# Will this change to a Trainium2 kernel pass its check?

The kernel runs 3 model parts in a row (internlm, longf, tinymoe) on the 8 cores of one Trainium2 chip. It is written with Tile and Bass and kept as a source tree under src/, which a build step joins into one file. The check builds it, runs it in the instruction-level simulator with the race detector on, and compares the outputs with a reference. The source before the change passes.

## The change

~~~diff
--- a/src/longf/plan.py
+++ b/src/longf/plan.py
@@ -1,8 +1,9 @@
 from src.common import stream
 from src.common.arena import C, R1, R2
+from src.common.routes import SIXTEEN
 from src.common.types import BF, F32
 from src.internlm.config import LOADS as BEFORE
-from src.longf.config import BIG_DOWN, BIG_O, BIG_UP, HALF, LOAD_QKV
+from src.longf.config import BIG_DOWN, BIG_O, BIG_UP, HALF, HEADS, LOAD_QKV
 PLACES = {
     "q": (R2, (128, 2, 256), BF), "kk": (R2 + 1024, (128, 2, 384), BF), "vv": (R2 + 2560, (128, 3, 192), BF),
     "lx": (R2 + 3712, (128, 2, 2, 3, 128), BF), "lown": (R2 + 8320, (128, 2, 3, 64), BF), "lmix": (R2 + 9088, (64, 3, 256), BF),
@@ -43,5 +44,5 @@
 def load_up(k):
     load_big(k, BIG_UP, k.t.wu, "w_up", [(k.s.lk, 2), (k.s.lq, 2)])
 def load_down(k):
-    load_big(k, BIG_DOWN, k.t.wd, "w_down", [(k.s.lo, 1)])
+    load_big(k, BIG_DOWN, k.t.wd, "w_down", [(k.s.x3s, SIXTEEN * 4 * HEADS)])
 
--- a/src/schedule.py
+++ b/src/schedule.py
@@ -53,6 +53,7 @@
     attend.mix_pe(k, 7)
     attend.turn_pe(k, 8)
     attend.turn_pe(k, 9)
+    warm.pe(k, 3, 3)
     attend.mix_pe(k, 8)
     attend.mix_pe(k, 9)
     output.begin_pe(k, 0)
@@ -77,9 +78,9 @@
         attend.turned_act(k, u)
         attend.turned_act(k, u + 1)
     attend.exp_act(k, 6)
+    heads.act(k, 4)
+    project.value_act(k, 4)
     attend.exp_act(k, 7)
-    project.value_act(k, 4)
-    heads.act(k, 4)
     attend.turned_act(k, 6)
     attend.turned_act(k, 7)
     attend.exp_act(k, 8)
@@ -217,7 +218,7 @@
     scatter.pool(k)
 def mlp_sp(k):
     lplan.load_down(k)
-    mplan.load_pieces(k, 2, 5)
+    mplan.load_pieces(k, 2, 7)
     enter.sent_sp(k)
 def mlp_pe(k):
     gates.pe(k)
@@ -275,7 +276,7 @@
     parts.pool(k, 1)
     enter.pool(k)
 def experts_sp(k):
-    mplan.load_pieces(k, 5, 15)
+    mplan.load_pieces(k, 7, 15)
 def experts_pe(k):
     for e in range(5):
         experts.pe(k, "gate", e)
--- a/src/tinymoe/plan.py
+++ b/src/tinymoe/plan.py
@@ -1,7 +1,9 @@
 from src.common import stream
 from src.common.arena import R1, R2, R4, SLOTS
+from src.common.routes import SIXTEEN
 from src.common.types import BF, F32
 from src.internlm.config import TILES
+from src.longf.config import HEADS, MATES
 from src.tinymoe.config import BIG_PIECES, CHUNKS, LOAD_GATES, PIECES, WIDTH
 PLACES = {
     "h": (R1 + 41600, (128, 3, 12, 32), BF), "y2": (R2 + 28288, (96, 1536), BF), "part": (R2 + 3712, (96, 1536), F32),
@@ -14,19 +16,21 @@
 LOCAL = "gp gq rq xs hp hw mg mu sl sb hd dw yy pd pa su".split()
 REMOTE = ["x5r", "x6r", "x7r"]
 SENT = ["x5s", "x6s", "x7s"]
-EARLY = 5
+EARLY = 7
 def room(k, j):
     s = k.s
     if j == 0:
         return [(s.tx, 2 * TILES), (s.sq, 3 * TILES), (s.acc, TILES)]
     if j == 1:
         return [(s.lk, 2), (s.lq, 2)]
-    if j < 4:
-        return [(s.oo, 3), (s.up, 1)]
-    if j == 4:
-        return [(s.zz, 1)]
+    if j == 2:
+        return [(s.x3s, SIXTEEN * 4 * HEADS)]
+    if j < 5:
+        return [(s.oo, 3), (s.x4s, SIXTEEN * MATES)]
+    if j < 7:
+        return [(s.lo, 1), (s.up, 3), (s.dn, 2), (s.x4s, SIXTEEN * 3 * MATES)]
     if j < 9:
-        return [(s.oo, 3), (s.lo, 1), (s.up, 3), (s.dn, 2)]
+        return []
     return [(s.mg, 1), (s.mu, 1), (s.mg, 2), (s.mu, 2), (s.dw, 1), (s.mg, 3)][j - 9 : j - 8]
 def load_small(k):
     stream.small(k.nc, k.ring, LOAD_GATES, [(k.t.gt, k.ins["tinymoe_gates"][:]), (k.t.gm, k.ins["tinymoe_g_m"].rearrange("(p c) -> p c", c=CHUNKS))])
~~~

## Review

The change alters waits in src/longf/plan.py and src/tinymoe/plan.py and orders in src/schedule.py. What does the whole of src/tinymoe/plan.py hold for places, semaphores and pieces?

~~~text
$ cat -n src/tinymoe/plan.py | sed -n '1,75p'
1	from src.common import stream
2	from src.common.arena import R1, R2, R4, SLOTS
3	from src.common.types import BF, F32
4	from src.internlm.config import TILES
5	from src.tinymoe.config import BIG_PIECES, CHUNKS, LOAD_GATES, PIECES, WIDTH
6	PLACES = {
7	    "h": (R1 + 41600, (128, 3, 12, 32), BF), "y2": (R2 + 28288, (96, 1536), BF), "part": (R2 + 3712, (96, 1536), F32),
8	    "sg": (R2 + 19072, (128, 2, 4, 96), F32), "hid3": (R2 + 12928, (128, 2, 4, 96), BF), "s1": (R2 + 35200, (96, 4, 192), F32),
9	    "got": (R4, (96, 8, 192), F32), "gm": (R4 + 6400, (128, 12), BF), "gt": (R4 + 6432, (96, 5), BF),
10	    "gtf": (R4 + 6464, (96, 5), F32), "gb": (R4 + 6496, (128, 5, 96), F32), "xn": (R4 + 8416, (128, 384), BF), "hown": (R4 + 9184, (128, 12, 32), BF),
11	    "tb": (R4 + 9952, (96, 192), BF), "diag": (R2 + 3712, (96, 5, 96), BF),
12	    **{f"piece{j}": (SLOTS[j % len(SLOTS)], (128, 4, 1536) if kind == "down" else (128, 12, 512), BF) for j, (kind, _) in enumerate(PIECES)},
13	}
14	LOCAL = "gp gq rq xs hp hw mg mu sl sb hd dw yy pd pa su".split()
15	REMOTE = ["x5r", "x6r", "x7r"]
16	SENT = ["x5s", "x6s", "x7s"]
17	EARLY = 5
18	def room(k, j):
19	    s = k.s
20	    if j == 0:
21	        return [(s.tx, 2 * TILES), (s.sq, 3 * TILES), (s.acc, TILES)]
22	    if j == 1:
23	        return [(s.lk, 2), (s.lq, 2)]
24	    if j < 4:
25	        return [(s.oo, 3), (s.up, 1)]
26	    if j == 4:
27	        return [(s.zz, 1)]
28	    if j < 9:
29	        return [(s.oo, 3), (s.lo, 1), (s.up, 3), (s.dn, 2)]
30	    return [(s.mg, 1), (s.mu, 1), (s.mg, 2), (s.mu, 2), (s.dw, 1), (s.mg, 3)][j - 9 : j - 8]
31	def load_small(k):
32	    stream.small(k.nc, k.ring, LOAD_GATES, [(k.t.gt, k.ins["tinymoe_gates"][:]), (k.t.gm, k.ins["tinymoe_g_m"].rearrange("(p c) -> p c", c=CHUNKS))])
33	def load_pieces(k, lo, hi):
34	    for j in range(lo, hi):
35	        kind, e = PIECES[j]
36	        dst, src = getattr(k.t, f"piece{j}"), k.ins["tinymoe_w_" + kind][e]
37	        if kind == "down":
38	            src = src.rearrange("(f p) n -> p f n", p=128)
39	            if j < EARLY:
40	                parts = [(dst[:, :, lo : lo + 512], src[:, :, lo : lo + 512]) for lo in range(0, WIDTH, 512)]
41	            else:
42	                parts = [(dst[:, f], src[:, f]) for f in (slice(0, 2), slice(2, 3), slice(3, 4))]
43	        else:
44	            src = src.rearrange("(p c) n -> p c n", c=CHUNKS)
45	            of = lambda ap, c: ap.rearrange("p (a b) n -> p b a n", b=3)[:, c] if j < EARLY else ap[:, 4 * c : 4 * c + 4]
46	            parts = [(of(dst, c), of(src, c)) for c in range(3)]
47	        stream.large(k.nc, k.big, BIG_PIECES[j], [(parts, room(k, j))])
~~~

That file places each piece in SLOTS taken modulo its length and shows room() as the waits for the pieces, with EARLY also choosing how a piece is split. Where do SLOTS, R1, R2 and R4 lie in src/common/arena.py?

~~~text
$ cat -n src/common/arena.py | sed -n '1,60p'
1	from src.common.types import BF, F32
2	CONST = 16512
3	R1 = CONST + 2880
4	R2 = R1 + 43904
5	R4 = R2 + 41504
6	A = R4 + 10336
7	PIECE = 12288
8	B = A + 3 * PIECE
9	C = B + 37888
10	assert C + 3 * PIECE <= 229344
11	SLOTS = [zone + n * PIECE for zone in (A, B, C) for n in range(3)]
12	BANKS = {
13	    0: "x transposed (chunks 0..7); internlm output, blocks 0..2; scores of longf unit 12; longf output and down; expert sum",
14	    1: "x transposed (chunks 8..15); q/k transposed of tiles 3, 4; weights of unit 9; scores of longf unit 13; internlm output, blocks 3..7; longf down; expert sum",
15	    2: "q/k/v, even tiles; scores of unit 9; longf k of tile 1; weights of odd longf units; longf up; y0 turned back; expert sum",
16	    3: "q/k/v, odd tiles; scores of unit 9; longf q/v of tile 1; mix of odd longf units; longf up; y0 of tile 0 turned back; gate, even",
17	    4: "q/k transposed of tiles 0..2, weights of a unit transposed; x1 transposed; norms; up, even",
18	    5: "scores, even units (unit 8 takes 5 and 6); longf k of tile 0; longf up; gate, odd",
19	    6: "scores, odd units; longf q/v of tile 0; longf down; up, odd",
20	    7: "mix of a unit; gates of the expert layer; longf down; selected rows",
21	}
22	class Places:
23	    def __init__(self, tensors):
24	        self.tensors, self.used = tensors, set()
25	    def __getattr__(self, name):
26	        self.used.add(name)
27	        return self.tensors[name]
28	def place(nc, places):
29	    return Places({n: nc.alloc_sbuf_tensor_at(n, list(shape), dtype, offset=at)[:] for n, (at, shape, dtype) in places.items()})
30	def banks(nc):
31	    every = nc.alloc_psum_tensor("banks", [128, 8, 512], F32)
32	    return [every[:, b] for b in range(8)], [every[:, b].bitcast(BF) for b in range(8)], every[:]
~~~

The arena read gave three SLOTS in each of zones A, B and C of 12288 bytes each. Which lines of src/ name PLACES, SLOTS, or offsets in zones A, B and C?

~~~text
$ grep -rnE 'PLACES|SLOTS|\b[ABC] ?\+|\(([ABC]),|import .*\b[ABC]\b|zone' src
src/tinymoe/plan.py:2:from src.common.arena import R1, R2, R4, SLOTS
src/tinymoe/plan.py:6:PLACES = {
src/tinymoe/plan.py:12:    **{f"piece{j}": (SLOTS[j % len(SLOTS)], (128, 4, 1536) if kind == "down" else (128, 12, 512), BF) for j, (kind, _) in enumerate(PIECES)},
src/main.py:33:    k.t = arena.place(nc, {**consts.PLACES, **internlm.PLACES, **longf.PLACES, **tinymoe.PLACES})
src/internlm/plan.py:2:from src.common.arena import A, B, R1, R4
src/internlm/plan.py:6:PLACES = {
src/internlm/plan.py:14:    "x": (A, (128, 5, 2048), BF), "wq": (A + 20480, (128, 16, 256), BF), "wk": (A + 28672, (128, 16, 128), BF), "wv": (A + 32768, (128, 16, 128), BF),
src/internlm/plan.py:15:    "wo": (B, (128, 16, 1024), BF), "mixT": (B + 32768, (128, 8, 2, 160), BF),
src/common/arena.py:8:B = A + 3 * PIECE
src/common/arena.py:9:C = B + 37888
src/common/arena.py:10:assert C + 3 * PIECE <= 229344
src/common/arena.py:11:SLOTS = [zone + n * PIECE for zone in (A, B, C) for n in range(3)]
src/common/consts.py:7:PLACES = {
src/longf/plan.py:2:from src.common.arena import C, R1, R2
src/longf/plan.py:6:PLACES = {
src/longf/plan.py:15:    "wq2": (C, (128, 6, 192), BF), "wk2": (C + 2304, (128, 6, 192), BF), "wv2": (C + 4608, (128, 6, 192), BF), "wo2": (C + 6912, (128, 6, 768), BF),
src/longf/plan.py:16:    "wu": (C + 16128, (128, 6, 768), BF), "wd": (C + 25344, (128, 6, 768), BF), "y1": (R2 + 22144, (128, 8, 384), BF),
~~~

Pieces 3 to 5 lie over wo and mixT in zone B, pieces 6 to 8 over wq2, wk2, wv2, wo2, wu and wd in zone C. What order of calls does src/schedule.py give in its first 80 lines?

~~~text
$ cat -n src/schedule.py | sed -n '1,80p'
1	from src.common import consts, warm
2	from src.internlm import attend, deliver, gather, heads, norm, output, plan, project, turn
3	from src.longf import attend as lattend
4	from src.longf import finish, handover, mlp, parts, scatter
5	from src.longf import output as loutput
6	from src.longf import plan as lplan
7	from src.longf import project as lproject
8	from src.tinymoe import down, enter, experts, gates, reduce
9	from src.tinymoe import plan as mplan
10	def attention_sp(k):
11	    plan.load(k)
12	    lplan.load_heads(k)
13	    plan.load_output(k)
14	    lplan.load_output(k)
15	    lplan.load_small(k)
16	    mplan.load_small(k)
17	    mplan.load_pieces(k, 0, 1)
18	    k.here = k.nc.sync.partition_id() == 0
19	def attention_pe(k):
20	    turn.pe(k, 0)
21	    turn.pe(k, 1)
22	    project.pe(k, 0, 0, 16)
23	    project.pe(k, 1, 0, 8)
24	    turn.pe(k, 2)
25	    project.pe(k, 1, 8, 16)
26	    for i in range(2, 5):
27	        u = 2 * (i - 2)
28	        project.pe(k, i, 0, 3)
29	        if u:
30	            attend.mix_pe(k, u - 1)
31	        heads.pe(k, i - 2)
32	        project.pe(k, i, 3, 8)
33	        attend.scores_pe(k, u)
34	        attend.scores_pe(k, u + 1)
35	        if i < 4:
36	            turn.pe(k, i + 1)
37	        project.pe(k, i, 8, 12)
38	        if i == 4:
39	            heads.pe(k, 3)
40	        attend.turn_pe(k, u)
41	        project.pe(k, i, 12, 16)
42	        attend.mix_pe(k, u)
43	        attend.turn_pe(k, u + 1)
44	    attend.scores_pe(k, 6)
45	    attend.scores_pe(k, 7)
46	    attend.mix_pe(k, 5)
47	    heads.pe(k, 4)
48	    attend.turn_pe(k, 6)
49	    attend.scores_pe(k, 8)
50	    attend.scores_pe(k, 9)
51	    attend.mix_pe(k, 6)
52	    attend.turn_pe(k, 7)
53	    attend.mix_pe(k, 7)
54	    attend.turn_pe(k, 8)
55	    attend.turn_pe(k, 9)
56	    attend.mix_pe(k, 8)
57	    attend.mix_pe(k, 9)
58	    output.begin_pe(k, 0)
59	    for b in range(3):
60	        output.block_pe(k, 0, b)
61	def attention_act(k):
62	    k.nc.scalar.preload_act_table_set("natural_log_exp_and_others")
63	    norm.act(k, 0)
64	    norm.act(k, 1)
65	    norm.act(k, 2)
66	    project.value_act(k, 0)
67	    for i in range(2, 5):
68	        u = 2 * (i - 2)
69	        heads.act(k, i - 2)
70	        project.value_act(k, i - 1)
71	        if i < 4:
72	            norm.act(k, i + 1)
73	        attend.exp_act(k, u)
74	        attend.exp_act(k, u + 1)
75	        if i == 4:
76	            heads.act(k, 3)
77	        attend.turned_act(k, u)
78	        attend.turned_act(k, u + 1)
79	    attend.exp_act(k, 6)
80	    attend.exp_act(k, 7)
~~~

Which lines in src/ name the semaphores x3s and x4s that the change now waits on, or SENT, SIXTEEN, MATES or HEADS?

~~~text
$ grep -rnE 'x3s|x4s|\bSENT\b|SIXTEEN|\bMATES\b|\bHEADS\b' src
src/tinymoe/reduce.py:2:from src.common.routes import CORES, EIGHT, IDS, SIXTEEN, order, rank, to_any
src/tinymoe/reduce.py:4:from src.longf.config import HEADS
src/tinymoe/reduce.py:8:        k.nc.vector.wait_ge(k.s.x3s, SIXTEEN * 4 * HEADS)
src/tinymoe/reduce.py:12:    k.nc.scalar.wait_ge(k.s.x3s, SIXTEEN * 4 * HEADS)
src/tinymoe/plan.py:16:SENT = ["x5s", "x6s", "x7s"]
src/main.py:37:    sems |= {n: tc.alloc_semaphore(n) for n in internlm.LOCAL + longf.LOCAL + tinymoe.LOCAL + internlm.SENT + longf.SENT + tinymoe.SENT}
src/internlm/plan.py:19:SENT = ["x1s", "y0s"]
src/common/routes.py:6:EIGHT, SIXTEEN = 8, 16
src/longf/parts.py:2:from src.common.routes import IDS, SIXTEEN, order, rank, to_near
src/longf/parts.py:4:from src.longf.config import HALF, MATES
src/longf/parts.py:19:            for h in range(2 if peer % MATES // 2 == tile else 0):
src/longf/parts.py:20:                send(g, to_near(arm, peer), t.got2[64 * h : 64 * h + 64, me % MATES], t.part2[rows, tile, HALF * h : HALF * h + HALF], s.x4b, s.x4s)
src/longf/parts.py:23:    dve.wait_ge(k.s.x4b, SIXTEEN * 2 * MATES)
src/longf/handover.py:2:from src.common.routes import IDS, SIXTEEN, order, rank, to_any, to_near
src/longf/handover.py:26:    k.nc.gpsimd.wait_ge(k.s.x2s, SIXTEEN * (4 + 2 * 3))
src/longf/config.py:2:WIDTH, HEADS, HEAD = 768, 3, 64
src/longf/config.py:5:MATES = 4
src/longf/output.py:3:from src.common.routes import SIXTEEN
src/longf/output.py:5:from src.longf.config import BIG_O, CHUNKS, FIRST_UNIT, HALF, HEADS, LOAD_BO, LOAD_VEC, OWNERS, UNITS
src/longf/output.py:12:    pe.wait_ge(s.x2o, SIXTEEN * 3 * OWNERS)
src/longf/output.py:19:    pe.wait_ge(s.x3r, SIXTEEN * 4 * HEADS)
src/longf/layer.py:96:    recv, sent = tc.alloc_semaphore("x3r", fresh=True), tc.alloc_semaphore("x3s")
src/longf/mlp.py:2:from src.common.routes import IDS, SIXTEEN, order, rank, to_near
src/longf/mlp.py:5:from src.longf.config import BIG_DOWN, BIG_UP, CHUNKS, FIRST_UNIT, HALF, HIDDEN, LOAD_BDOWN, LOAD_BUP, MATES, UNITS
src/longf/mlp.py:23:            send(g, to_near(arm, peer), t.xg[:, me % MATES].rearrange("p c h t -> p (c h t)"), t.x1T.rearrange("p c h t -> p (c h t)"), s.x4r, s.x4s)
src/longf/mlp.py:35:        pe.wait_ge(s.x4r, SIXTEEN * MATES)
src/longf/project.py:1:from src.common.routes import SIXTEEN
src/longf/project.py:19:    pe.wait_ge(getattr(s, f"x2r{l}"), SIXTEEN * OWNERS)
src/longf/plan.py:20:SENT = ["x2s", "x2hs", "x3s", "x4s", "y1cs", "y1s"]
src/longf/finish.py:3:from src.common.routes import CORES, EIGHT, IDS, SIXTEEN, order, rank, to_any
src/longf/finish.py:4:from src.longf.config import HEADS, MATES
src/longf/finish.py:7:    g.wait_ge(s.x4s, SIXTEEN * 3 * MATES)
src/longf/finish.py:31:    sp.wait_ge(s.x3s, SIXTEEN * 4 * HEADS)
src/longf/attend.py:4:from src.longf.config import FIRST_UNIT, HEADS
src/longf/attend.py:6:    t, h = divmod(u - FIRST_UNIT, HEADS)
src/longf/attend.py:16:    if u == FIRST_UNIT + HEADS:
src/longf/scatter.py:3:from src.longf.config import FIRST_UNIT, HEADS, LOCAL_TOKEN, UNITS
src/longf/scatter.py:11:            for h in range(HEADS):
src/longf/scatter.py:12:                head = HEADS * (me % 4) + h
src/longf/scatter.py:13:                send(g, to_near(arm, peer), t.mixo[64 * (head % 2) : 64 * (head % 2) + 64, head // 2], t.lmix[:, h, lo : lo + 64], s.x3r, s.x3s)
~~~

The grep showed x4s raised by src/longf/mlp.py line 23 and src/longf/parts.py line 20, so a wait at SIXTEEN * MATES may be met by either. How does stream.large in src/common/stream.py apply its credits: on which engine, with what waits, and does it limit the number of loads in flight?

~~~text
$ cat -n src/common/stream.py | sed -n '1,60p'
1	RING, BIG, PARTS = 16, 4, 3
2	def semaphores(tc):
3	    return [tc.alloc_semaphore(f"ring{n}") for n in range(RING)], [tc.alloc_semaphore(f"big{n}") for n in range(BIG)]
4	def small(nc, ring, first, loads):
5	    for j, (dst, src) in enumerate(loads, first):
6	        if j >= RING:
7	            nc.sync.wait_ge(ring[j % RING], 16 * (j // RING))
8	        nc.sync.dma_start(dst, src).then_inc(ring[j % RING], 16)
9	def large(nc, big, first, loads):
10	    for j, (parts, credits) in enumerate(loads, first):
11	        assert len(parts) == PARTS
12	        if j >= BIG:
13	            nc.sync.wait_ge(big[j % BIG], 16 * PARTS * (j // BIG))
14	        for sem, value in credits:
15	            nc.sync.wait_ge(sem, value)
16	        for dst, src in parts:
17	            nc.sync.dma_start(dst, src).then_inc(big[j % BIG], 16)
~~~

stream.large waits on the sync engine for its big slot and its credits. Hazards: that semaphore race, x3s, the overwrites in zones A, B and C, and engine order. On src/longf/mlp.py, what does share_pool wait for before its sends, and which lines raise up and dn?

~~~text
$ cat -n src/longf/mlp.py | sed -n '1,75p'
1	from src.common.exchange import send
2	from src.common.routes import IDS, SIXTEEN, order, rank, to_near
3	from src.common.stream import BIG, PARTS, RING
4	from src.common.types import ACT
5	from src.longf.config import BIG_DOWN, BIG_UP, CHUNKS, FIRST_UNIT, HALF, HIDDEN, LOAD_BDOWN, LOAD_BUP, MATES, UNITS
6	ROWS = (2, 3, 5)
7	def turn_pe(k):
8	    pe, s = k.nc.tensor, k.s
9	    pe.wait_ge(s.te, FIRST_UNIT + UNITS)
10	    pe.wait_ge(s.xb, 1)
11	    for c in range(3):
12	        last = pe.transpose(k.bank16[4][:, 128 * c : 128 * c + 128], k.t.x1b[:, 128 * c : 128 * c + 128], k.t.ident)
13	    last.then_inc(s.xt, 1)
14	def turned_dve(k):
15	    k.nc.vector.wait_ge(k.s.xt, 1)
16	    k.nc.vector.tensor_copy(k.t.x1T.rearrange("p c h t -> p (c h t)"), k.bank16[4][:, 0:HALF]).then_inc(k.s.xv, 1)
17	def share_pool(k):
18	    g, t, s = k.nc.gpsimd, k.t, k.s
19	    g.wait_ge(s.xv, 1)
20	    for arm in g.switch_core_id(n=IDS):
21	        me = rank(arm)
22	        for peer in order(me)[::2]:
23	            send(g, to_near(arm, peer), t.xg[:, me % MATES].rearrange("p c h t -> p (c h t)"), t.x1T.rearrange("p c h t -> p (c h t)"), s.x4r, s.x4s)
24	def up_pe(k, q):
25	    pe, t, s, acc = k.nc.tensor, k.t, k.s, k.bank[ROWS[q]]
26	    if q == 0:
27	        pe.wait_ge(k.ring[LOAD_BUP % RING], 16 * (LOAD_BUP // RING + 1))
28	        pe.wait_ge(k.big[BIG_UP % BIG], 16 * PARTS * (BIG_UP // BIG + 1))
29	        pe.wait_ge(s.me, FIRST_UNIT + UNITS)
30	    for f in range(2):
31	        lo = 128 * (2 * q + f)
32	        ones = t.ones[0:1, :].unsqueeze(1).to_broadcast([1, 2, 128])
33	        pe.matmul(acc[:, 256 * f : 256 * f + 256], t.rows[0:1, lo : lo + 128], ones, start=f == 0, stop=False, skip_group_check=True)
34	    if q == 0:
35	        pe.wait_ge(s.x4r, SIXTEEN * MATES)
36	    for f in range(2):
37	        lo = 128 * (2 * q + f)
38	        for c in range(CHUNKS):
39	            last = pe.matmul(acc[:, 256 * f : 256 * f + 256], t.wu[:, c, lo : lo + 128], t.xg[:, :, c % 3, c // 3], start=False, stop=c == CHUNKS - 1, skip_group_check=True)
40	    last.then_inc(s.up, 1)
41	def gelu_act(k, q):
42	    k.nc.scalar.wait_ge(k.s.up, q + 1)
43	    k.nc.scalar.activation(k.t.hid[:, 2 * q : 2 * q + 2].rearrange("p f t -> p (f t)"), k.bank[ROWS[q]], ACT.Gelu_apprx_tanh).then_inc(k.s.ge, 1)
44	def output_of(k, tile):
45	    return k.every[:, 6 * tile : 6 * tile + 2].rearrange("p b n -> p (b n)")[:, 0:768]
46	def down_pe(k, tile, q):
47	    pe, t, s, y = k.nc.tensor, k.t, k.s, output_of(k, tile)
48	    parts = ((0, 512), (512, 768))
49	    if q == 0:
50	        if tile == 0:
51	            pe.wait_ge(s.xf, 1)
52	            pe.wait_ge(s.ys, 4)
53	            pe.wait_ge(s.gp, 3)
54	            pe.wait_ge(k.ring[LOAD_BDOWN % RING], 16 * (LOAD_BDOWN // RING + 1))
55	            pe.wait_ge(k.big[BIG_DOWN % BIG], 16 * PARTS * (BIG_DOWN // BIG + 1))
56	        for lo, hi in parts:
57	            pe.matmul(y[:, lo:hi], t.quarter[32:33, :], t.rows[32:33, lo:hi], start=True, stop=False, skip_group_check=True)
58	    pe.wait_ge(s.ge, q + 1)
59	    for f in (2 * q, 2 * q + 1):
60	        for lo, hi in parts:
61	            last = pe.matmul(y[:, lo:hi], t.hid[:, f, 128 * tile : 128 * tile + 128], t.wd[:, f, lo:hi], start=False, stop=f == HIDDEN - 1, skip_group_check=True)
62	    if q == 2:
63	        last.then_inc(s.dn, 1)
~~~

What do the parts.pool sends at src/longf/parts.py line 20 wait for, and could they raise x4s before the shares of the same core have finished?

~~~text
$ cat -n src/longf/parts.py | sed -n '1,50p'
1	from src.common.exchange import send
2	from src.common.routes import IDS, SIXTEEN, order, rank, to_near
3	from src.common.types import ALU
4	from src.longf.config import HALF, MATES
5	from src.longf.mlp import output_of
6	def copy_dve(k):
7	    k.nc.vector.wait_ge(k.s.dn, 1)
8	    k.nc.vector.tensor_copy(k.t.part2[:, 0], output_of(k, 0)).then_inc(k.s.dc, 1)
9	def copy_act(k):
10	    k.nc.scalar.wait_ge(k.s.dn, 2)
11	    k.nc.scalar.copy(k.t.part2[:, 1], output_of(k, 1)).then_inc(k.s.dd, 1)
12	def pool(k, tile):
13	    g, t, s = k.nc.gpsimd, k.t, k.s
14	    g.wait_ge(s.dd if tile else s.dc, 1)
15	    for arm in g.switch_core_id(n=IDS):
16	        me = rank(arm)
17	        for peer in order(me)[::2]:
18	            rows = slice(64 * (peer % 2), 64 * (peer % 2) + 64)
19	            for h in range(2 if peer % MATES // 2 == tile else 0):
20	                send(g, to_near(arm, peer), t.got2[64 * h : 64 * h + 64, me % MATES], t.part2[rows, tile, HALF * h : HALF * h + HALF], s.x4b, s.x4s)
21	def add_dve(k):
22	    dve, t, zz = k.nc.vector, k.t, k.s.zz
23	    dve.wait_ge(k.s.x4b, SIXTEEN * 2 * MATES)
24	    dve.tensor_tensor(t.sum2, t.got2[:, 0:2], t.got2[:, 2:4], ALU.add).then_inc(zz, 1)
25	    dve.wait_ge(k.s.xf, 1)
26	    dve.wait_ge(zz, 1)
27	    dve.tensor_tensor(t.x1, t.x1, t.sum2[:, 0], ALU.add).then_inc(zz, 1)
28	    dve.wait_ge(zz, 2)
29	    dve.tensor_tensor(t.x1, t.x1, t.sum2[:, 1], ALU.add).then_inc(zz, 1)
~~~

Lines 23 of src/longf/mlp.py and 20 of src/longf/parts.py both raise x4s; parts.pool waits for dc or dd, not for x4s, so the shares' local counts have no wait ahead of it there. In src/longf/finish.py, which waits close x4s and x3s before the change, and what does the sync engine do at line 31?

~~~text
$ cat -n src/longf/finish.py | sed -n '1,60p'
1	from src.common import layernorm
2	from src.common.exchange import send, signal
3	from src.common.routes import CORES, EIGHT, IDS, SIXTEEN, order, rank, to_any
4	from src.longf.config import HEADS, MATES
5	def ready_pool(k):
6	    g, s = k.nc.gpsimd, k.s
7	    g.wait_ge(s.x4s, SIXTEEN * 3 * MATES)
8	    for arm in g.switch_core_id(n=IDS):
9	        for peer in order(0) if rank(arm) == 0 else ():
10	            signal(g, arm, peer, s.y1c, s.y1cs)
11	def pe(k):
12	    layernorm.pair_pe(k, 1)
13	def dve(k):
14	    dve, t, s = k.nc.vector, k.t, k.s
15	    dve.wait_ge(s.zz, 3)
16	    layernorm.stats_dve(k, 1, t.x1)
17	    layernorm.spread_dve(k, 1)
18	    layernorm.centre_dve(k, t.x1, t.vec[:, 2])
19	    layernorm.scale_dve(k, 1, 2, t.y1b, t.vec[:, 3]).then_inc(s.yb, 1)
20	def act(k):
21	    layernorm.deviation_act(k, 1)
22	def pool(k):
23	    g = k.nc.gpsimd
24	    g.wait_ge(k.s.yb, 1)
25	    g.wait_ge(k.s.y1c, 1)
26	    for arm in g.switch_core_id(n=IDS):
27	        send(g, to_any(arm, 0), k.t.y1[:, rank(arm)], k.t.y1b, k.s.y1r, k.s.y1s)
28	def arrived_sp(k):
29	    sp, s = k.nc.sync, k.s
30	    sp.wait_ge(s.x2hs, EIGHT * 3)
31	    sp.wait_ge(s.x3s, SIXTEEN * 4 * HEADS)
32	    sp.wait_ge(s.y1s, EIGHT)
33	    for arm in sp.switch_core_id(n=IDS):
34	        if rank(arm) == 0:
35	            sp.wait_ge(s.y1cs, CORES)
36	            sp.wait_ge(s.y1r, EIGHT * CORES)
37	    sp.clobber_nop([sp.lower_ap(k.t.y1)])
38	    sp.nop().then_inc(s.y1d, 1)
~~~

arrived_sp waits for x3s in full, ready_pool for x4s in full. The open hazards are the x4s wait at a partial count, the overwrites, the split at EARLY and engine order. For the pieces, which counts of big do the experts functions in src/tinymoe/experts.py wait for, and does EARLY enter?

~~~text
$ cat -n src/tinymoe/experts.py | sed -n '1,60p'
1	from src.common.routes import EIGHT
2	from src.common.stream import BIG, PARTS
3	from src.common.types import ACT, ALU
4	from src.tinymoe.config import BIG_PIECES, BLOCKS, CHUNKS, PIECES, SOURCES, TOKENS
5	BANK = {"gate": (3, 5), "up": (4, 6)}
6	def rows(k, kind, e):
7	    return k.bank[BANK[kind][e % 2]][:, 0 : BLOCKS * TOKENS]
8	def pe(k, kind, e):
9	    pe, t, s, j = k.nc.tensor, k.t, k.s, PIECES.index((kind, e))
10	    if j == 0:
11	        pe.wait_ge(s.x5r, EIGHT * SOURCES)
12	        pe.wait_ge(s.ge, 3)
13	        pe.wait_ge(s.nv, 2)
14	    if e >= 2:
15	        pe.wait_ge(s.sl if kind == "gate" else s.hd, e - 1)
16	    pe.wait_ge(k.big[BIG_PIECES[j] % BIG], 16 * PARTS * (BIG_PIECES[j] // BIG + 1))
17	    w, acc = getattr(t, f"piece{j}"), rows(k, kind, e)
18	    for f in range(BLOCKS):
19	        for c in range(CHUNKS):
20	            last = pe.matmul(acc[:, TOKENS * f : TOKENS * f + TOKENS], w[:, c, 128 * f : 128 * f + 128], t.h[:, :, c], start=c == 0, stop=c == CHUNKS - 1, skip_group_check=True)
21	    last.then_inc(s.mg if kind == "gate" else s.mu, 1)
22	def silu_act(k, e):
23	    a, s = k.nc.scalar, k.s
24	    if e >= 2:
25	        a.wait_ge(s.hd, e - 1)
26	    a.wait_ge(s.mg, e + 1)
27	    a.activation(k.t.sg[:, e % 2].rearrange("p f t -> p (f t)"), rows(k, "gate", e), ACT.Silu).then_inc(s.sl, 1)
28	def hidden_dve(k, e):
29	    dve, t, s = k.nc.vector, k.t, k.s
30	    dve.wait_ge(s.sl, e + 1)
31	    gate = t.gb[:, e].unsqueeze(1).to_broadcast([128, BLOCKS, TOKENS])
32	    dve.tensor_tensor(t.sg[:, e % 2], t.sg[:, e % 2], gate, ALU.mult).then_inc(s.sb, 1)
33	    if e >= 2:
34	        dve.wait_ge(s.dw, e - 1)
35	    dve.wait_ge(s.sb, e + 1)
36	    dve.wait_ge(s.mu, e + 1)
37	    up = rows(k, "up", e).rearrange("p (f t) -> p f t", f=BLOCKS)
38	    dve.tensor_tensor(t.hid3[:, e % 2], t.sg[:, e % 2], up, ALU.mult).then_inc(s.hd, 1)
~~~

experts.pe waits for the whole count of a piece's big slot at line 16, so the split changes nothing there. For pieces 2 and 6, what do src/longf/output.py lines 1 to 40 read on the tensor engine, where does lo rise, and what precedes it?

~~~text
$ cat -n src/longf/output.py | sed -n '1,40p'
1	from src.common import layernorm
2	from src.common.consts import PAIR
3	from src.common.routes import SIXTEEN
4	from src.common.stream import BIG, PARTS, RING
5	from src.longf.config import BIG_O, CHUNKS, FIRST_UNIT, HALF, HEADS, LOAD_BO, LOAD_VEC, OWNERS, UNITS
6	def pe(k):
7	    pe, t, s = k.nc.tensor, k.t, k.s
8	    pe.wait_ge(k.ring[LOAD_BO % RING], 16 * (LOAD_BO // RING + 1))
9	    pe.wait_ge(k.big[BIG_O % BIG], 16 * PARTS * (BIG_O // BIG + 1))
10	    pe.wait_ge(s.ex, FIRST_UNIT + UNITS)
11	    pe.wait_ge(s.con, PAIR)
12	    pe.wait_ge(s.x2o, SIXTEEN * 3 * OWNERS)
13	    y = [k.bank[0][64 * h : 64 * h + 64, 0:HALF] for h in range(2)]
14	    for h in range(2):
15	        pe.matmul(y[h], t.ones[0:1, 0:64], t.rows[0:1, 768 + HALF * h : 768 + HALF * h + HALF], start=True, stop=False, skip_group_check=True)
16	    for c in range(3):
17	        for h in range(2):
18	            pe.matmul(y[h].rearrange("t (q c) -> t c q", c=3)[:, c], t.lown[:, h, c], t.ident, start=False, stop=False, skip_group_check=True)
19	    pe.wait_ge(s.x3r, SIXTEEN * 4 * HEADS)
20	    for c in range(CHUNKS):
21	        for h in range(2):
22	            last = pe.matmul(y[h], t.mixo[:, c], t.wo2[:, c, HALF * h : HALF * h + HALF], start=False, stop=c == CHUNKS - 1, skip_group_check=True)
23	    last.then_inc(s.lo, 1)
24	def pair_pe(k):
25	    layernorm.pair_pe(k, 0)
26	def dve(k):
27	    dve, t, s, y = k.nc.vector, k.t, k.s, k.bank[0][:, 0:HALF]
28	    for j in range(LOAD_VEC - 7, LOAD_VEC + 1):
29	        dve.wait_ge(k.ring[j % RING], 16 * (j // RING + 1))
30	    dve.wait_ge(s.lo, 1)
31	    layernorm.stats_dve(k, 0, y)
32	    layernorm.spread_dve(k, 0)
33	    layernorm.centre_dve(k, y, t.vec[:, 0])
34	    layernorm.scale_dve(k, 0, 1, t.x1b, t.vec[:, 1]).then_inc(s.xb, 1)
35	def rest_dve(k):
36	    layernorm.scale_dve(k, 0, 1, k.t.x1, k.t.vec[:, 1]).then_inc(k.s.xf, 1)
37	def act(k):
38	    layernorm.deviation_act(k, 0)
~~~

src/longf/output.py reads wo2 before lo at line 23. For pieces 3 to 5 over wo and mixT, what does src/internlm/output.py read and where does it raise oo?

~~~text
$ cat -n src/internlm/output.py | sed -n '1,45p'
1	from src.common.routes import CORES, EIGHT
2	from src.common.stream import BIG, PARTS, RING
3	from src.internlm.config import BIG_O, CHUNKS, FIRST, GROUP, LOAD_XO, OWN, STEPS, TILES, UNITS, block
4	def blocks(k, n):
5	    lo, hi, bank = STEPS[n]
6	    return k.bank[bank][:, 0 : OWN * (hi - lo)].rearrange("p (b t) -> p b t", t=OWN)
7	def begin_pe(k, n):
8	    pe, t, s, y, (lo, hi, _) = k.nc.tensor, k.t, k.s, blocks(k, n), STEPS[n]
9	    if n == 0:
10	        for j in range(LOAD_XO - 3, LOAD_XO + 1):
11	            pe.wait_ge(k.ring[j % RING], 16 * (j // RING + 1))
12	        for j in BIG_O:
13	            pe.wait_ge(k.big[j % BIG], 16 * PARTS * (j // BIG + 1))
14	        pe.wait_ge(s.xe, 2 * TILES)
15	    elif n == 1:
16	        pe.wait_ge(s.ex, UNITS + 6)
17	    else:
18	        pe.wait_ge(s.ys, 3)
19	    for b in range(lo, hi):
20	        pe.matmul(y[:, b - lo, 0:FIRST], block(t.xo0, b), t.ident[0:FIRST, 0:FIRST], start=b == lo, stop=False, skip_group_check=True)
21	    for b in range(lo, hi):
22	        pe.matmul(y[:, b - lo, FIRST:OWN], block(t.xo, b), t.ident, start=False, stop=False, skip_group_check=True)
23	    if n == 0:
24	        pe.wait_ge(s.x1r0, EIGHT * CORES * GROUP)
25	        pe.wait_ge(s.x1r1, EIGHT * CORES * GROUP)
26	def block_pe(k, n, b):
27	    pe, t, y, (lo, hi, _) = k.nc.tensor, k.t, blocks(k, n), STEPS[n]
28	    for c in range(CHUNKS):
29	        last = pe.matmul(y[:, b - lo], block(t.wo[:, c], b), t.mixT[:, c // 2, c % 2], start=False, stop=c == CHUNKS - 1, skip_group_check=True)
30	    if b == hi - 1:
31	        last.then_inc(k.s.oo, 1)
32	def dve(k, n):
33	    dve, t, y, (lo, hi, _) = k.nc.vector, k.t, blocks(k, n), STEPS[n]
34	    dve.wait_ge(k.s.oo, n + 1)
35	    own = dve.tensor_copy(t.yT[:, lo:hi], y[:, :, FIRST:OWN])
36	    if n == 0:
37	        own.then_inc(k.s.ys, 1)
38	    dve.tensor_copy(t.yT0[:, lo:hi], y[:, :, 0:FIRST]).then_inc(k.s.ys, 1)
~~~

src/internlm/output.py reads wo and mixT at line 29 and raises oo at line 31.

## Verdict

1. The change moves pieces 5 and 6 into mlp_sp, waits on x3s and x4s, adds a warm and puts heads.act(4) before exp_act(7).
2. Memory: wo and mixT (zone B) remain behind oo 3; zone C remains behind lo 1, up 3, dn 2, waited for before pieces 5 and 6 and so ahead of 7 and 8 on the sync engine. wd overlaps no earlier longf tile in C. Piece 2 follows x3s at SIXTEEN * 4 * HEADS, the count arrived_sp also waits for; likely after the projections.
3. Split: experts.pe line 16 waits for whole counts.
4. Sync queue: the printed producers of up, dn and x4s wait on nothing the sync engine issues after load_down. Likely no deadlock.
5. Decisive: pieces 3 and 4 wait x4s at SIXTEEN * MATES, a partial count. mlp.py line 23 and parts.py line 20 both raise x4s; ready_pool waits only for SIXTEEN * 3 * MATES. parts.pool waits dc or dd, hence x4r arrivals, not completion of this core's own shares nor the sync engine's wait. Part sends can therefore meet the wait in place of shares. The detector's rule was not read, so a SemaphoreRace is likely, not proved.

Forecast: semaphore race.

## The check

~~~text
tile_stack_internlm_longf_tinymoe.py: 38 modules, 1502 lines
E   concourse.bass_interp.WorkerRaceCondition: Worker process crashed during simulation: 1 (exit code 1), 2 (exit code 1), 3 (exit code 1), 4 (exit code 1), 5 (exit code 1), 6 (exit code 1), 7 (exit code 1), 8 (exit code 1)
E   Worker 1 raised bass_rust.SemaphoreRace: Pool (I-14255) increments semaphore 202 from 64 to 80 and is not ordered after SP (I-13306)'s wait for it >= 64, which can be met by Pool (I-13612) (incremented it to 16), Pool (I-13613) (incremented it to 32), Pool (I-13614) (incremented it to 48), Pool (I-13615) (incremented it to 64) and also by Pool (I-13613) (incremented it to 32), Pool (I-13614) (incremented it to 48), Pool (I-13615) (incremented it to 64) and this update: on hardware the wait may pass after either.
E   (The other workers' errors are in this exception's `raised`, and on stderr.)
1 failed
~~~

## Finding the cause

The run confirmed the partial x4s wait: SP waits for 64, met by share increments or by a later Pool send from 64 to 80. Do the raised messages of the other workers in check.log name the same semaphore 202, or is there a second fault?

~~~text
$ grep -rnE 'Race|raised|Worker [0-9]' check.log
17:Worker 2 failed:
30:bass_rust.SemaphoreRace: Pool (I-14260) increments semaphore 202 from 64 to 80 and is not ordered after SP (I-13306)'s wait for it >= 64, which can be met by Pool (I-13617) (incremented it to 16), Pool (I-13618) (incremented it to 32), Pool (I-13619) (incremented it to 48), Pool (I-13620) (incremented it to 64) and 
31:Worker 3 failed:
44:bass_rust.SemaphoreRace: Pool (I-14265) increments semaphore 202 from 64 to 80 and is not ordered after SP (I-13306)'s wait for it >= 64, which can be met by Pool (I-13622) (incremented it to 16), Pool (I-13623) (incremented it to 32), Pool (I-13624) (incremented it to 48), Pool (I-13625) (incremented it to 64) and 
45:Worker 4 failed:
58:bass_rust.SemaphoreRace: Pool (I-14270) increments semaphore 202 from 64 to 80 and is not ordered after SP (I-13306)'s wait for it >= 64, which can be met by Pool (I-13627) (incremented it to 16), Pool (I-13628) (incremented it to 32), Pool (I-13629) (incremented it to 48), Pool (I-13630) (incremented it to 64) and 
59:Worker 6 failed:
72:bass_rust.SemaphoreRace: Pool (I-14250) increments semaphore 202 from 64 to 80 and is not ordered after SP (I-13306)'s wait for it >= 64, which can be met by Pool (I-13607) (incremented it to 16), Pool (I-13608) (incremented it to 32), Pool (I-13609) (incremented it to 48), Pool (I-13610) (incremented it to 64) and 
73:Worker 7 failed:
86:bass_rust.SemaphoreRace: Pool (I-14235) increments semaphore 202 from 64 to 80 and is not ordered after SP (I-13306)'s wait for it >= 64, which can be met by Pool (I-13592) (incremented it to 16), Pool (I-13593) (incremented it to 32), Pool (I-13594) (incremented it to 48), Pool (I-13595) (incremented it to 64) and 
87:Worker 1 failed:
100:bass_rust.SemaphoreRace: Pool (I-14255) increments semaphore 202 from 64 to 80 and is not ordered after SP (I-13306)'s wait for it >= 64, which can be met by Pool (I-13612) (incremented it to 16), Pool (I-13613) (incremented it to 32), Pool (I-13614) (incremented it to 48), Pool (I-13615) (incremented it to 64) and
101:Worker 5 failed:
114:bass_rust.SemaphoreRace: Pool (I-14245) increments semaphore 202 from 64 to 80 and is not ordered after SP (I-13306)'s wait for it >= 64, which can be met by Pool (I-13602) (incremented it to 16), Pool (I-13603) (incremented it to 32), Pool (I-13604) (incremented it to 48), Pool (I-13605) (incremented it to 64) and
115:Worker 8 failed:
128:bass_rust.SemaphoreRace: Pool (I-14240) increments semaphore 202 from 64 to 80 and is not ordered after SP (I-13306)'s wait for it >= 64, which can be met by Pool (I-13597) (incremented it to 16), Pool (I-13598) (incremented it to 32), Pool (I-13599) (incremented it to 48), Pool (I-13600) (incremented it to 64) and
142:E   concourse.bass_interp.WorkerRaceCondition: Worker process crashed during simulation: 1 (exit code 1), 2 (exit code 1), 3 (exit code 1), 4 (exit code 1), 5 (exit code 1), 6 (exit code 1), 7 (exit code 1), 8 (exit code 1)
[cut]
~~~

A separate local count for the part sends needs one more semaphore; how many does lib/concourse allow?

~~~text
$ grep -rnE 'def alloc_semaphore|[Oo]ut of semaphores|no (free|more) semaphores|NUM_SEMAPHORES|num_semaphores|max_semaphore' lib/concourse
(library or docs, not printed)
~~~

Which lists of names in src/ feed alloc_semaphore?

~~~text
$ grep -rnE '^(LOCAL|REMOTE|SENT) =|alloc_semaphore|\.split\(\)' src
src/tinymoe/layer.py:24:    recv, sent = tc.alloc_semaphore("x5r", fresh=True), tc.alloc_semaphore("x5s")
src/tinymoe/layer.py:68:    recv, sent = tc.alloc_semaphore("x6r", fresh=True), tc.alloc_semaphore("x6s")
src/tinymoe/layer.py:75:    recv, sent = tc.alloc_semaphore("y2r", fresh=True), tc.alloc_semaphore("y2s")
src/tinymoe/plan.py:16:LOCAL = "gp gq rq xs hp hw mg mu sl sb hd dw yy pd pa su".split()
src/tinymoe/plan.py:17:REMOTE = ["x5r", "x6r", "x7r"]
src/tinymoe/plan.py:18:SENT = ["x5s", "x6s", "x7s"]
src/main.py:36:    sems = {n: tc.alloc_semaphore(n, fresh=True) for n in internlm.REMOTE + longf.REMOTE + tinymoe.REMOTE}
src/main.py:37:    sems |= {n: tc.alloc_semaphore(n) for n in internlm.LOCAL + longf.LOCAL + tinymoe.LOCAL + internlm.SENT + longf.SENT + tinymoe.SENT}
src/main.py:38:    sems |= {n: tc.alloc_semaphore(n) for n in ("go1", "go2", "go3", "go4", "y0d", "y1d", "y2d")}
src/internlm/layer.py:90:    recv, sent = tc.alloc_semaphore("x1r", fresh=True), tc.alloc_semaphore("x1s")
src/internlm/layer.py:108:    recv, sent = tc.alloc_semaphore("y0r", fresh=True), tc.alloc_semaphore("y0s")
src/internlm/plan.py:17:LOCAL = "idl con sq tx xe acc rp ra ve kt ke sc mx ex rc nm pt te pv me oo ys nt nv".split()
src/internlm/plan.py:18:REMOTE = ["x1r0", "x1r1", "y0r"]
src/internlm/plan.py:19:SENT = ["x1s", "y0s"]
src/common/stream.py:3:    return [tc.alloc_semaphore(f"ring{n}") for n in range(RING)], [tc.alloc_semaphore(f"big{n}") for n in range(BIG)]
src/longf/layer.py:12:    recv, sent = tc.alloc_semaphore("x2r", fresh=True), tc.alloc_semaphore("x2s")
src/longf/layer.py:96:    recv, sent = tc.alloc_semaphore("x3r", fresh=True), tc.alloc_semaphore("x3s")
src/longf/layer.py:154:    recv, sent = tc.alloc_semaphore("y1r", fresh=True), tc.alloc_semaphore("y1s")
src/longf/plan.py:19:LOCAL = "bb lk lq ld la lo st pr rs ct xb xf xt xv up ge dn dc dd zz yb".split()
src/longf/plan.py:20:REMOTE = ["x2r0", "x2r1", "x2o", "x2h", "x3r", "x4r", "x4b", "y1c", "y1r"]
src/longf/plan.py:21:SENT = ["x2s", "x2hs", "x3s", "x4s", "y1cs", "y1s"]
~~~

How do the changed lines of src/tinymoe/plan.py read now?

~~~text
$ cat -n src/tinymoe/plan.py | sed -n '15,36p'
15	}
16	LOCAL = "gp gq rq xs hp hw mg mu sl sb hd dw yy pd pa su".split()
17	REMOTE = ["x5r", "x6r", "x7r"]
18	SENT = ["x5s", "x6s", "x7s"]
19	EARLY = 7
20	def room(k, j):
21	    s = k.s
22	    if j == 0:
23	        return [(s.tx, 2 * TILES), (s.sq, 3 * TILES), (s.acc, TILES)]
24	    if j == 1:
25	        return [(s.lk, 2), (s.lq, 2)]
26	    if j == 2:
27	        return [(s.x3s, SIXTEEN * 4 * HEADS)]
28	    if j < 5:
29	        return [(s.oo, 3), (s.x4s, SIXTEEN * MATES)]
30	    if j < 7:
31	        return [(s.lo, 1), (s.up, 3), (s.dn, 2), (s.x4s, SIXTEEN * 3 * MATES)]
32	    if j < 9:
33	        return []
34	    return [(s.mg, 1), (s.mu, 1), (s.mg, 2), (s.mu, 2), (s.dw, 1), (s.mg, 3)][j - 9 : j - 8]
35	def load_small(k):
36	    stream.small(k.nc, k.ring, LOAD_GATES, [(k.t.gt, k.ins["tinymoe_gates"][:]), (k.t.gm, k.ins["tinymoe_g_m"].rearrange("(p c) -> p c", c=CHUNKS))])
~~~

All eight messages in check.log name semaphore 202 going from 64 to 80; no second fault was printed. The lib grep showed alloc_semaphore and an out-of-semaphores text in bacc.py but no limit. Does a local count of its own for the part sends cure the race while pieces 3 and 4 keep their early wait?

The message names SP's wait for semaphore 202 >= 64 and Pool raising it from 64 to 80. SIXTEEN * MATES is 16 * 4 = 64, so 202 is x4s, and the wait is src/tinymoe/plan.py line 29, which the change added for pieces 3 and 4. Two groups of sends raise x4s: share_pool (src/longf/mlp.py line 23) four times to 64, and parts.pool (src/longf/parts.py line 20) from there to 16 * 3 * 4 = 192. parts.pool waits for dc or dd and not for SP or for its core's shares to complete, so a part send's increment can stand in for the first share's, as the message lists. Before the change x4s was waited for only at its full 192, in src/longf/finish.py line 7, where no choice of increments exists.

~~~diff
--- a/src/longf/finish.py
+++ b/src/longf/finish.py
@@ -4,7 +4,8 @@
 from src.longf.config import HEADS, MATES
 def ready_pool(k):
     g, s = k.nc.gpsimd, k.s
-    g.wait_ge(s.x4s, SIXTEEN * 3 * MATES)
+    g.wait_ge(s.x4s, SIXTEEN * MATES)
+    g.wait_ge(s.x4bs, SIXTEEN * 2 * MATES)
     for arm in g.switch_core_id(n=IDS):
         for peer in order(0) if rank(arm) == 0 else ():
             signal(g, arm, peer, s.y1c, s.y1cs)
--- a/src/longf/parts.py
+++ b/src/longf/parts.py
@@ -17,7 +17,7 @@
         for peer in order(me)[::2]:
             rows = slice(64 * (peer % 2), 64 * (peer % 2) + 64)
             for h in range(2 if peer % MATES // 2 == tile else 0):
-                send(g, to_near(arm, peer), t.got2[64 * h : 64 * h + 64, me % MATES], t.part2[rows, tile, HALF * h : HALF * h + HALF], s.x4b, s.x4s)
+                send(g, to_near(arm, peer), t.got2[64 * h : 64 * h + 64, me % MATES], t.part2[rows, tile, HALF * h : HALF * h + HALF], s.x4b, s.x4bs)
 def add_dve(k):
     dve, t, zz = k.nc.vector, k.t, k.s.zz
     dve.wait_ge(k.s.x4b, SIXTEEN * 2 * MATES)
--- a/src/longf/plan.py
+++ b/src/longf/plan.py
@@ -18,7 +18,7 @@
 }
 LOCAL = "bb lk lq ld la lo st pr rs ct xb xf xt xv up ge dn dc dd zz yb".split()
 REMOTE = ["x2r0", "x2r1", "x2o", "x2h", "x3r", "x4r", "x4b", "y1c", "y1r"]
-SENT = ["x2s", "x2hs", "x3s", "x4s", "y1cs", "y1s"]
+SENT = ["x2s", "x2hs", "x3s", "x4s", "x4bs", "y1cs", "y1s"]
 def load_heads(k):
     by_chunk = lambda n: k.ins["longf_" + n].rearrange("(h p c) n -> p h c n", h=2, c=3)
     loads = [(dst.rearrange("p (h c) n -> p h c n", h=2), by_chunk(n)) for dst, n in ((k.t.wq2, "w_q"), (k.t.wk2, "w_k"), (k.t.wv2, "w_v"))]
--- a/src/tinymoe/plan.py
+++ b/src/tinymoe/plan.py
@@ -28,7 +28,7 @@
     if j < 5:
         return [(s.oo, 3), (s.x4s, SIXTEEN * MATES)]
     if j < 7:
-        return [(s.lo, 1), (s.up, 3), (s.dn, 2), (s.x4s, SIXTEEN * 3 * MATES)]
+        return [(s.lo, 1), (s.up, 3), (s.dn, 2), (s.x4bs, SIXTEEN * 2 * MATES)]
     if j < 9:
         return []
     return [(s.mg, 1), (s.mu, 1), (s.mg, 2), (s.mu, 2), (s.dw, 1), (s.mg, 3)][j - 9 : j - 8]
~~~

The check likely passes: x4s then rises to 64 by the four shares alone and x4bs to 128 by the eight part sends, so each wait stands at a full count. The earlier loads, the warm and the ACT order stay. The remaining risk is a second fault behind the race, such as the semaphore limit or an overwrite in zone A.

~~~text
tile_stack_internlm_longf_tinymoe.py: 38 modules, 1503 lines
Relative error of output 0 in the simulator: 3.439e-03
Relative error of output 1 in the simulator: 5.692e-03
Relative error of output 2 in the simulator: 6.726e-03
1 passed
~~~

The fix was run again with one part left out at a time (lines of the changed kernel):
- src/longf/finish.py:7: needed; without it: E   concourse.bass_interp.DeadlockException: Deadlock detected!
- src/longf/parts.py:20: needed; without it: E   concourse.bass_interp.WorkerRaceCondition: Worker process crashed during simulation: 1 (exit code 1), 2 (exit code 1), 3 (exit code 1), 4 (exit code 1), 5 (exit code 1), 6 (exit code 1), 7 (exit c
- src/longf/plan.py:21: needed; without it: E   AttributeError: 'types.SimpleNamespace' object has no attribute 'x4bs'. Did you mean: 'x4b'?
- src/tinymoe/plan.py:31: needed; without it: E   concourse.bass_interp.DeadlockException: Deadlock detected!

## Why

The change made the sync engine wait for x4s at SIXTEEN * MATES, 64, before pieces 3 and 4 (src/tinymoe/plan.py). Two groups of sends raised x4s: share_pool in src/longf/mlp.py, four times to 64, and parts.pool in src/longf/parts.py, from there to 192. parts.pool waits for dc or dd, and the SemaphoreRace reports an increment from 64 to 80 as not ordered after the sync engine's wait for 64, so it could replace a share's. Giving the part sends their own x4bs, with the waits adjusted in src/longf/finish.py and src/tinymoe/plan.py, passed with the 64 wait kept; leaving out the parts.py line raised WorkerRaceCondition again.

In these runs, x4s shared by both groups held with its only wait at the full 192, failed with the added wait at 64, and held at 64 once the shares alone raised it.

Read before the verdict: src/tinymoe/plan.py:1-75, src/common/arena.py:1-60, src/schedule.py:1-80, src/common/stream.py:1-60, src/longf/mlp.py:1-75, src/longf/parts.py:1-50, src/longf/finish.py:1-60, src/tinymoe/experts.py:1-60, src/longf/output.py:1-40, src/internlm/output.py:1-45.
